# Will this change to a Trainium2 kernel pass its check?

The kernel runs 3 model parts in a row (pythia410, gru, glmedge) on the 8 cores of one Trainium2 chip. It is written with Tile and Bass and kept as a source tree under src/, which a build step joins into one file. The check builds it, runs it in the instruction-level simulator with the race detector on, and compares the outputs with a reference. The source before the change passes.

## The change

~~~diff
--- a/src/pythia410/attend.py
+++ b/src/pythia410/attend.py
@@ -13,30 +13,28 @@
             pairs.append((bank, pe.mark(pe.eng.matmul(bank.f32(n), m.qk[rows, h, ts], m.qk[rows, 2 + h, c * 512:c * 512 + n], start=True, stop=True))))
         for h, (bank, a) in enumerate(pairs):
             s, out = bank.f32(n), m.mx[:, j, h, c:c + 1]
-            dve.wait(a, m.nm_free[j], k.rest, before[h])
+            dve.wait(a, m.nm_free[j], m.nm_clear, k.rest, before[h])
             if c == 0 and not last:
                 b = dve.mark(dve.eng.tensor_reduce(out, s, axis=AX.X, op=ALU.max, negate=True))
             else:
                 first = m.mx[:, j, h, c - 1:c] if c else -FAR
                 mask = k.wide[:, 512 - n:512] if last else k.wide[:, 0:1].to_broadcast([P, n])
-                b = dve.mark(dve.eng.tensor_tensor_reduce(s, s, mask, -1.0, first, op0=ALU.add, op1=ALU.min, accum_out=m.nm[:, j, h:h + 1] if last else out))
+                b = dve.mark(dve.eng.tensor_tensor_reduce(s, s, mask, -1.0, first, op0=ALU.add, op1=ALU.min, accum_out=m.nm[:, j, 64 * (1 - h):64 * (1 - h) + 1] if last else out))
             bank.free = (b,)
             before[h] = m.nm_in[t] = b
         yield 0.03 + n * 0.0005
 def shift(L, m, k, ring, t):
     pe, dve, j, ts = L.pe, L.dve, t % 2, slice(t * P, (t + 1) * P)
     bank = ring.take(pe)
-    pe.wait(m.nm_in[t])
-    rows = [slice(64, 65), slice(0, 1)]
-    for h in range(2):
-        ins = turn(pe, bank.bf16(BF16, P)[rows[h], :], m.nm[:, j, h:h + 1], k.ident)
-    m.nm_free[j] = a = pe.mark(ins)
+    pe.wait(m.nm_in[t], m.nm_clear)
+    out = bank.bf16(BF16, P)[0:65, :]
+    m.nm_free[j] = a = pe.mark(turn(pe, out, m.nm[:, j, :], k.ident))
     dve.wait(a)
     for h in range(2):
-        ins = dve.eng.tensor_copy(m.qk[rows[h], h, ts], bank.bf16(BF16, P)[rows[h], :])
+        ins = dve.eng.tensor_copy(m.qk[0:1, 1, ts] if h else m.qk[64:65, 0, ts], out[0:1, :] if h else out[64:65, :])
     m.nm_in[t] = dve.mark(ins)
     bank.free = (m.nm_in[t],)
-    yield 0.14
+    yield 0.07
 def weights(L, m, k, ring, t):
     pe, act, ts = L.pe, L.act, slice(t * P, (t + 1) * P)
     for h in range(2):
@@ -45,7 +43,7 @@
             jn = min(4, t + 1 - j0)
             bank = ring.take(pe)
             s = bank.f32(jn, P)
-            pe.wait(m.nm_in[t], m.pick_in, k.rest)
+            pe.wait(m.nm_in[t], m.zeros_in, k.rest)
             for j in range(j0, j0 + jn):
                 ins = pe.eng.matmul(s[:, j - j0, :], m.qk[:, 2 + h, j * P:(j + 1) * P], m.qk[:, h, ts], start=True, stop=(j != t))
                 if j == t:
--- a/src/pythia410/loads.py
+++ b/src/pythia410/loads.py
@@ -1,7 +1,7 @@
 from src.common.names import P, bass
 from src.pythia410.config import CH
 def vectors(m, stream, i, part):
-    cols = ((("g_a", 0, 8), ("b_a", 8, 8)), (("g_m", 16, 8), ("b_m", 24, 8), ("b_up", 32, 4), ("b_o", 36, 1), ("b_down", 37, 1)))[part]
+    cols = ((("g_a", 0, 8), ("b_a", 8, 8)), (("g_m", 16, 8), ("b_m", 24, 8), ("b_up", 32, 4)), (("b_o", 36, 1), ("b_down", 37, 1)))[part]
     m.vec_in[part] = [stream.load(m.vecb[:, at:at + n], i[name].rearrange("(p k) -> p k", p=P)) for name, at, n in cols]
 def biases(m, stream, i):
     m.brow_in = [stream.load(m.brow[:, a, :], i[k].rearrange("(o p) -> o p", o=1)) for a, k in enumerate(("b_q", "b_k", "b_v"))]
--- a/src/pythia410/plan.py
+++ b/src/pythia410/plan.py
@@ -8,10 +8,10 @@
             ("vecb", (P, 38), BF16), ("vec", (P, 38), F32), ("cs", (P, 2, 8, NT), BF16), ("st", (P, 3, 2, 6), F32), ("mv", (P, 3, 2), F32), ("rs", (P, 3), F32),
             ("fr", (P, 2, 4, 16), F32), ("m4", (P, 2, 4, 4, 8), F32), ("qb", (P, 2, 4, 64), BF16),
             ("wdn", (P, 4, D), BF16), ("wo", (P, D), BF16), ("qk", (P, 4, T), BF16), ("va", (P, NT, 2, 65), BF16),
-            ("mx", (P, 2, 2, 4), F32), ("idle", (P, 1), F32), ("nm", (P, 2, 2), BF16), ("xs", (P, CHUNKS - 1, KT, 32), BF16, (0, 4)), ("pT", (P, 4, NT, P), BF16, (1, 5)), ("rc", (P, 2, 2), F32),
+            ("mx", (P, 2, 2, 4), F32), ("idle", (P, 1), F32), ("nm", (P, 2, 65), BF16), ("xs", (P, CHUNKS - 1, KT, 32), BF16, (0, 4)), ("pT", (P, 4, NT, P), BF16, (1, 5)), ("rc", (P, 2, 2), F32),
             ("mix", (P, 2, 2, 64), BF16), ("mixT", (P, 2, CH), BF16), ("hid", (P, 2, 4, CH), BF16),
             ("part", (P, CORES, CH), BF16, (1, 5)), ("recv", (P, CORES, CH), BF16),
-            ("xc", (P, NT, P), BF16), ("y0T", (P, CH), BF16), ("odd", (P, 4, P), BF16), ("rowsT", (P, 2, P), BF16),
+            ("xc", (P, NT, P), BF16), ("sum", (P, 4, P), F32), ("y0T", (P, CH), BF16), ("odd", (P, 4, P), BF16), ("rowsT", (P, 2, P), BF16),
             ("xg", (P, CORES, 512), BF16)]
 def place(arena, at):
     f, mid = arena.table("p", front(), at, (0, 4))
@@ -23,6 +23,6 @@
     m.xh_in, m.xh_done, m.x_in, m.xs_in, m.land_in, m.xT_in, m.xT_done, m.vec_in = {}, {}, {}, {}, {}, {0: [None] * 2}, {}, {}
     m.qb_free, m.qk_in, m.v_in, m.nm_in, m.nm_free, m.pT_in, m.pT_free = [None] * 2, {}, {}, {}, [None] * 2, {}, [None] * 4
     m.mix_free, m.mixT_in, m.mixT_free, m.hid_in, m.hid_free = [None] * 2, {}, [None] * 2, {}, [None] * 2
-    m.part_in, m.part_sent, m.mix_in, m.recv_in, m.y_read, m.rows_sent, m.xg_in = {}, [None] * 2, {}, {}, None, (), {}
+    m.part_in, m.part_sent, m.mix_in, m.recv_in, m.y_read, m.rows_sent, m.xg_in, m.sum_free = {}, [None] * 2, {}, {}, None, (), {}, None
     return m, mid, end
 
--- a/src/pythia410/prepare.py
+++ b/src/pythia410/prepare.py
@@ -3,20 +3,18 @@
 from src.common.pe import chain, turn
 from src.pythia410.config import KT, NT, T
 def zeros(L, m, k):
-    act = L.act
-    act.wait(k.rest)
+    pool = L.pool
     for i in range(4):
-        rows = slice(0, 64) if i % 2 else slice(64, P)
-        ins = act.eng.copy(m.qk[rows, i, :], k.wide[rows, 0:1].to_broadcast([64, T]))
-    m.zeros_in = act.mark(ins)
+        ins = pool.eng.memset(m.qk[0:64, i, :] if i % 2 else m.qk[64:P, i, :], 0.0)
+    pool.wait(pool.mark(ins))
+    for h in range(2):
+        ins = pool.eng.memset(m.qk[0:1, 3, :] if h else m.qk[64:65, 2, :], 1.0)
+    m.zeros_in = m.pick_in = pool.mark(ins)
 def constants(L, m, k):
+    m.nm_clear = L.pool.mark(L.pool.eng.memset(m.nm[:], 0.0))
     m.ones_in = L.pool.mark(L.pool.eng.memset(m.va[:, :, :, 64:65], 1.0))
-    L.act.wait(k.ready, m.zeros_in)
+    L.act.wait(k.ready)
     k.wide_in = L.act.mark(L.act.eng.copy(k.ident32[:], k.ident[:]))
-    for h in range(2):
-        row = slice(0, 1) if h else slice(64, 65)
-        ins = L.act.eng.copy(m.qk[row, 2 + h, :], k.ones[row, 0:1].to_broadcast([1, T]))
-    m.pick_in = L.act.mark(ins)
 def angles(L, m, k, ring):
     pe, dve = L.pe, L.dve
     bank = ring.take(pe)
@@ -45,7 +43,7 @@
 def up(L, m, ring):
     pe, dve = L.pe, L.dve
     dve.wait(*m.vec_in[1])
-    ready = dve.mark(dve.eng.tensor_copy(m.vec[:, 16:38], m.vecb[:, 16:38]))
+    ready = dve.mark(dve.eng.tensor_copy(m.vec[:, 16:36], m.vecb[:, 16:36]))
     bank = ring.take(pe)
     pe.wait(*m.vec_in[1], *m.wup_in)
     out = bank.f32(4)
@@ -54,7 +52,8 @@
     a = pe.mark(ins)
     dve.wait(a, ready)
     b = dve.mark(dve.eng.tensor_tensor(m.bup[:], out, m.vec[:, 32:36], op=ALU.add))
-    dve.eng.tensor_tensor(m.bout[:], m.vec[:, 36:37], m.vec[:, 37:38], op=ALU.add)
     bank.free = (b,)
     m.wup_ready = fold(L, [m.wup[:, j, :] for j in range(KT)], m.vec[:, 16:16 + KT], a, ready, act=2)
+    dve.wait(*m.vec_in[2])
+    dve.mark(dve.eng.tensor_tensor(m.bout[:], m.vecb[:, 36:37], m.vecb[:, 37:38], op=ALU.add))
 
--- a/src/pythia410/qkv.py
+++ b/src/pythia410/qkv.py
@@ -26,8 +26,8 @@
         for i in range(2):
             ins = turn(pe, tq[:, i, :], m.qb[:, j, 2 * i:2 * i + 2, :].rearrange("p h e -> p (h e)"), k.ident)
         m.qb_free[j] = b = pe.mark(ins)
-        act.wait(b, m.zeros_in)
-        dve.wait(b, m.zeros_in)
+        act.wait(b)
+        dve.wait(b)
         m.qk_in[t] = (act.mark(act.eng.copy(m.qk[0:64, 0:4:2, ts], tq[0:64])), dve.mark(dve.eng.tensor_copy(m.qk[64:P, 1:4:2, ts], tq[64:P])))
         bank.free = m.qk_in[t]
         yield 0.13
--- a/src/pythia410/total.py
+++ b/src/pythia410/total.py
@@ -1,25 +1,27 @@
-from src.common.names import ACT, ALU, BF16, CORES, P
-from src.common.pe import chain, turn
+from src.common.names import ALU, BF16, P
+from src.common.pe import turn
 def total(L, m, k, ring, X, Q, c, y0d):
-    pe, act, dve = L.pe, L.act, L.dve
+    pe, act, dve, pool = L.pe, L.act, L.dve, L.pool
     for j in range(2):
         t, ts = 2 * c + j, slice(j * P, (j + 1) * P)
         bank = ring.take(pe)
         s = bank.f32(P)
         pe.wait(m.xc_in)
-        pe.eng.matmul(s, m.xc[:, t, :], k.ident[:], start=True, stop=False)
-        pe.wait(m.recv_in[c][j])
-        a = pe.mark(chain(pe, s, [(k.ident[:], m.recv[:, i, ts]) for i in range(CORES)], first=False))
+        a = pe.mark(pe.eng.matmul(s, m.xc[:, t, :], k.ident[:], start=True, stop=True))
+        pool.wait(m.recv_in[c][j], m.sum_free)
+        b = pool.mark(pool.eng.tensor_tensor(m.sum[:], m.recv[:, 0:4, ts], m.recv[:, 4:8, ts], op=ALU.add))
+        for n in (2, 1):
+            pool.wait(b)
+            b = pool.mark(pool.eng.tensor_tensor(m.sum[:, 0:n], m.sum[:, 0:n], m.sum[:, n:2 * n], op=ALU.add))
+        dve.wait(a, b)
+        add = lambda out, cut: dve.mark(dve.eng.scalar_tensor_tensor(out, m.sum[:, 0, cut], m.bout[:], s[:, cut], op0=ALU.add, op1=ALU.add))
         if c < 4:
-            odd = slice(j * P // 2, (j + 1) * P // 2)
-            dve.wait(a)
-            o = dve.mark(dve.eng.tensor_scalar(m.odd[:, c, odd], s[:, 1:P:2], m.bout[:], None, op0=ALU.add))
-            m.xg_in[t], _ = X.odd.gather(m.xg[:, :, t * P // 2:(t + 1) * P // 2], m.odd[:, c, odd], "R p t -> S p R t", o)
-            act.wait(o)
-        act.wait(a, m.y_read)
-        y = act.mark(act.eng.activation(m.y0T[:, ts], s, ACT.Identity, bias=m.bout[:]))
+            o = add(m.odd[:, c, j * P // 2:(j + 1) * P // 2], slice(1, P, 2))
+            m.xg_in[t], _ = X.odd.gather(m.xg[:, :, t * P // 2:(t + 1) * P // 2], m.odd[:, c, j * P // 2:(j + 1) * P // 2], "R p t -> S p R t", o)
+        dve.wait(m.y_read)
+        y = m.sum_free = add(m.y0T[:, ts], slice(0, P))
         bank.free = (y,)
-        yield 0.6
+        yield 0.1
     bank = ring.take(pe)
     pe.wait(y)
     out = bank.bf16(BF16, 2, P)
--- a/src/schedule.py
+++ b/src/schedule.py
@@ -26,15 +26,15 @@
 def begin(w):
     L, S, Q, k, p, ring = w.L, w.S, w.Q, w.k, w.p, w.ring
     loads.own_tokens(p, S, w.pi, w.pid)
+    loads.vectors(p, S, w.pi, 1)
     loads.up_weights(p, S, w.pi)
-    loads.vectors(p, S, w.pi, 1)
+    loads.vectors(p, S, w.pi, 2)
     table(L, p, k)
     p.warmed = warm(L, ring, 3, p.xin[:, 1, 0:128], p.xin[:, 1, 0:512], *p.x_in[1])
     norm(L, p, k, 0)
     prepare.angles(L, p, k, ring)
     consts.rest(L, k)
     first(L, p, k, ring, 0)
-    prepare.zeros(L, p, k)
 def prepares(w):
     L, k, p, ring = w.L, w.k, w.p, w.ring
     prepare.qkv(L, p, k, ring)
@@ -42,6 +42,8 @@
     prepare.constants(L, p, k)
     yield 0.0
     prepare.up(L, p, ring)
+    yield 0.0
+    prepare.zeros(L, p, k)
     yield 0.0
 def others(w):
     L, k, v, g, e = w.L, w.k, w.v, w.g, w.e
@@ -142,7 +144,7 @@
     e_loads.out_weights(e, S, w.ei, p.xT_done[4])
     yield 0.0
 ORDER = (
-    ("L NPNPN FF N TP FF VV UU BB UU A O L BBBB T X",
+    ("L NPNPN FF N TPP FF VV UU BB UU A O L BBBB T X",
      "FF O BBBB UU B FF UU A XL BBBBBBBBBT",
      "VV O F BB F C BBBB UU FF BBBB C B UU A C LL BBBB G B GG BBBB",
      "X VVVV F B C B F M GGG C BBBBBBBB FF 0 T UU BBBB CO L B G BVB GG BVB 0 BVBBVBB",
@@ -151,7 +153,7 @@
      "G GG E 2 U C FF KK LL V C 1 U V 1 U V E U A B C 2 V G GG",
      "BBB EEE 2 BBB 1 V 2 KK LL 2 V EEEE G B GG 3 BBBBBB E KK L BB E BB 2 B E BB E 4 3 BB E E 3 BB 3 E 3 BB E E B 4 4 C 4 4"),
     ("CC EEE 3",),
-    ("W 4",),
+    ("4",),
 )
 def parts(w):
     chains = dict(P=prepares(w), N=norms(w.L, w.p, w.k, w.ring), F=fronts(w), V=maxima(w), U=ups(w), X=spreads(w), B=backs(w), C=close(w), T=late_sends(w), O=others(w), G=gru_steps(w), W=fillers(w), A=tables(w),
~~~

## Review

The change moves the zero fills to the Pool engine, drops waits on m.zeros_in in qkv.py, adds tiles sum and a wider nm, and reorders the schedule. What do the chain definitions in src/schedule.py show about where prepares stands against fronts?

~~~text
$ cat -n src/schedule.py | sed -n '1,80p'
1	from src.common import consts
2	from src.common.weave import play
3	from src.glmedge import attend as e_attend
4	from src.glmedge import loads as e_loads
5	from src.glmedge import prepare as e_prepare
6	from src.glmedge import project as e_project
7	from src.glmedge.output import output
8	from src.gru import loads as g_loads
9	from src.gru import mlp as g_mlp
10	from src.gru import prepare as g_prepare
11	from src.gru import steps
12	from src.gru.config import GROUPS
13	from src.pythia410 import attend, loads, prepare
14	from src.pythia410.down import down
15	from src.pythia410.ln import first, norm, norms, send, spread, warm
16	from src.pythia410.qkv import qkv
17	from src.pythia410.total import total
18	from src.pythia410.up import table, up
19	def first_loads(w):
20	    p, S, Q = w.p, w.S, w.Q
21	    loads.angles(p, S, w.pi)
22	    loads.vectors(p, S, w.pi, 0)
23	    loads.biases(p, S, w.pi)
24	    loads.first_tokens(p, Q, w.pi)
25	    loads.qkv_weights(p, Q, w.pi)
26	def begin(w):
27	    L, S, Q, k, p, ring = w.L, w.S, w.Q, w.k, w.p, w.ring
28	    loads.own_tokens(p, S, w.pi, w.pid)
29	    loads.up_weights(p, S, w.pi)
30	    loads.vectors(p, S, w.pi, 1)
31	    table(L, p, k)
32	    p.warmed = warm(L, ring, 3, p.xin[:, 1, 0:128], p.xin[:, 1, 0:512], *p.x_in[1])
33	    norm(L, p, k, 0)
34	    prepare.angles(L, p, k, ring)
35	    consts.rest(L, k)
36	    first(L, p, k, ring, 0)
37	    prepare.zeros(L, p, k)
38	def prepares(w):
39	    L, k, p, ring = w.L, w.k, w.p, w.ring
40	    prepare.qkv(L, p, k, ring)
41	    yield 0.0
42	    prepare.constants(L, p, k)
43	    yield 0.0
44	    prepare.up(L, p, ring)
45	    yield 0.0
46	def others(w):
47	    L, k, v, g, e = w.L, w.k, w.v, w.g, w.e
48	    g_loads.vectors(v, w.S, w.gi, w.pid)
49	    e_loads.vectors(v, w.S, w.ei)
50	    yield 0.0
51	    e_prepare.tables(L, e)
52	    e_loads.angles(e, w.S, w.ei)
53	    yield 0.0
54	    v.turn(L, w.ring.take(L.pe), k.ident, k.ready)
55	    yield from g_prepare.state(L, g, v, k, w.ring)
56	    yield from e_prepare.rotation(L, e, k)
57	def fronts(w):
58	    for c in range(5):
59	        yield from qkv(w.L, w.p, w.k, w.ring, c)
60	def maxima(w):
61	    for t in range(10):
62	        yield from attend.peaks(w.L, w.p, w.k, w.ring, t)
63	def spreads(w):
64	    for c in range(1, 5):
65	        yield from spread(w.L, w.p, c)
66	def ups(w):
67	    for c in range(5):
68	        yield from up(w.L, w.p, w.k, w.ring, c)
69	def tables(w):
70	    while True:
71	        table(w.L, w.p, w.k)
72	        yield 0.0
73	def fillers(w):
74	    while True:
75	        warm(w.L, w.ring, 2, w.k.ident[:], w.k.wide[:], w.k.rest)
76	        yield 0.5
77	def backs(w):
78	    L, p, k, ring = w.L, w.p, w.k, w.ring
79	    for c in range(5):
80	        front = [(f, t) for f in (attend.shift, attend.weights) for t in (2 * c, 2 * c + 1)]
~~~

The reading shows prepare.zeros last in begin, so the change moves it behind the second and third steps of prepares. Hazards to decide: shift writing row 64 of m.qk before the Pool fill, room for the sum tile, reuse of m.recv and m.sum, counts of the split load, and Pool order. What does the rest of src/schedule.py run between them?

~~~text
$ cat -n src/schedule.py | sed -n '77,156p'
77	def backs(w):
78	    L, p, k, ring = w.L, w.p, w.k, w.ring
79	    for c in range(5):
80	        front = [(f, t) for f in (attend.shift, attend.weights) for t in (2 * c, 2 * c + 1)]
81	        for f, t in sorted(front, key=lambda x: x[1]) if c == 4 else front:
82	            yield from f(L, p, k, ring, t)
83	        for t in (2 * c, 2 * c + 1):
84	            yield from attend.mix(L, p, k, ring, t)
85	        yield from attend.turn_mix(L, p, k, ring, c)
86	        yield from down(L, p, ring, w.X, c)
87	def late_sends(w):
88	    for c in range(1, 5):
89	        send(w.p, w.X, c, w.p.land_in.get(c - 1), *(w.p.recv_in[0] if c == 4 else ()))
90	        yield 0.0
91	def close(w):
92	    for c in range(5):
93	        yield from total(w.L, w.p, w.k, w.ring, w.X, w.Q, c, w.y0d)
94	def gru_steps(w):
95	    for s in range(8):
96	        yield from steps.drive(w.L, w.g, w.p.xg, w.p.xg_in, s)
97	        yield from steps.step(w.L, w.g, w.v, w.X, s)
98	def gru_rows(w, n):
99	    L, g, k, ring = w.L, w.g, w.k, w.ring
100	    yield from g_mlp.project(L, g, w.v, ring, w.X, w.p.odd, n)
101	    yield from g_mlp.center(L, g, k, ring, n)
102	    yield from g_mlp.widen(L, g, k, ring, w.X, n)
103	    yield from g_mlp.narrow(L, g, k, ring, w.X, w.Q, w.y1d[n], n)
104	    if n == 0:
105	        yield from g_mlp.first(L, g, k, ring, w.X, w.e.yg[:])
106	def glm_keys(w):
107	    for q in range(6):
108	        yield from e_prepare.keys(w.L, w.e, w.k, w.ring, q)
109	def glm(w):
110	    L, e, k, ring = w.L, w.e, w.k, w.ring
111	    yield from e_project.rms(L, e, w.v, k, ring, w.pid, w.g.yg_in)
112	    yield from e_project.project(L, e, ring)
113	    yield from e_project.rotate(L, e, k, ring)
114	    yield from e_attend.scores(L, e, k, ring)
115	    yield from e_attend.soft(L, e, k, ring)
116	    yield from e_attend.mix(L, e, ring, w.X)
117	    yield from output(L, e, k, ring, w.X, w.Q, w.pid, w.y2d)
118	def later_loads(w):
119	    S, p, g, e = w.S, w.p, w.g, w.e
120	    S.longest = 512
121	    loads.down_weights(p, S, w.pi)
122	    yield 0.0
123	    S.ahead = 8
124	    S.lane.wait(p.land_in[1])
125	    loads.columns(p, S, w.pi, w.pid)
126	    g_loads.recurrent(g, S, w.gi, w.pid)
127	    yield 0.0
128	    S.ahead = 4
129	    g_loads.mlp(g, S, w.gi)
130	    yield 0.0
131	    for q in range(6):
132	        e_loads.keys(e, S, w.ei, q)
133	        yield 0.0
134	        if q == 1:
135	            e_loads.kv_weights(e, S, w.ei)
136	            e_loads.values(e, S, w.ei)
137	            yield 0.0
138	            e_loads.q_weights(e, S, w.ei, 0, *p.xT_in[4], p.xT_done[3])
139	            yield 0.0
140	            e_loads.q_weights(e, S, w.ei, 1)
141	            yield 0.0
142	    e_loads.out_weights(e, S, w.ei, p.xT_done[4])
143	    yield 0.0
144	ORDER = (
145	    ("L NPNPN FF N TP FF VV UU BB UU A O L BBBB T X",
146	     "FF O BBBB UU B FF UU A XL BBBBBBBBBT",
147	     "VV O F BB F C BBBB UU FF BBBB C B UU A C LL BBBB G B GG BBBB",
148	     "X VVVV F B C B F M GGG C BBBBBBBB FF 0 T UU BBBB CO L B G BVB GG BVB 0 BVBBVBB",
149	     "00 BB U 0 G U C GG A X LL BBBB 1 C BBBB 0 0 BBBB C"),
150	    ("B GGG 1 BBBB 1 BBBBB FF",
151	     "G GG E 2 U C FF KK LL V C 1 U V 1 U V E U A B C 2 V G GG",
152	     "BBB EEE 2 BBB 1 V 2 KK LL 2 V EEEE G B GG 3 BBBBBB E KK L BB E BB 2 B E BB E 4 3 BB E E 3 BB 3 E 3 BB E E B 4 4 C 4 4"),
153	    ("CC EEE 3",),
154	    ("W 4",),
155	)
156	def parts(w):
~~~

For the missing order between the Pool fill of m.qk and shift on the vector engine, which lines of src/ use the Pool engine, its marks, or the names zeros_in, pick_in and ones_in?

~~~text
$ grep -rnE 'pool|zeros_in|pick_in|ones_in' src
src/main.py:69:                    getattr(w.X, n).settle(w.L.pool)
src/main.py:70:                w.L.pool.wait(*w.hello)
src/common/sections.py:16:    work = [lanes.pe, lanes.act, lanes.dve, lanes.pool]
src/common/sections.py:27:            done.setdefault((lanes.pool.sem, 1), []).append(ap)
src/common/names.py:8:ENGINES = {mybir.EngineType.PE: "pe", mybir.EngineType.Activation: "act", mybir.EngineType.DVE: "dve", mybir.EngineType.Pool: "pool", mybir.EngineType.SP: "sp"}
src/common/lanes.py:29:        for k, eng in (("pe", nc.tensor), ("act", nc.scalar), ("dve", nc.vector), ("pool", nc.gpsimd), ("sp", nc.sync)):
src/common/consts.py:5:    pool = L.pool
src/common/consts.py:6:    g = pool.eng
src/common/consts.py:7:    pool.wait(pool.mark(g.memset(k.ident[:], 0.0)))
src/common/consts.py:10:    k.ready = pool.mark(g.memset(k.ones[:], 1.0))
src/common/consts.py:12:    pool = L.pool
src/common/consts.py:13:    g = pool.eng
src/common/consts.py:14:    a = pool.mark(g.memset(k.mask[:], 0.0)), pool.mark(g.memset(k.wide[:], 0.0))
src/common/consts.py:16:    pool.wait(*a)
src/common/consts.py:19:    k.rest = pool.mark(ins)
src/common/exchange.py:3:        self.pool, self.depth, self.k = lanes.pool, depth, 0
src/common/exchange.py:11:        g, (turn, i) = self.pool.eng, divmod(self.k, self.depth)
src/common/exchange.py:13:        self.pool.wait(*after)
src/common/exchange.py:15:        self.pool.flag()
src/common/exchange.py:18:        inc = self.pool.eng.remote_dma_broadcast_local_sem_inc
src/common/exchange.py:24:    ins = lanes.pool.eng.remote_sem_update_broadcast(heard, told)
src/common/norms.py:4:    pool, n, lane = L.pool, v.shape[0], lane or L.dve
src/common/norms.py:9:    pool.wait(k.ready, lane.mark(ins))
src/common/norms.py:10:    return pool.mark(pool.eng.tensor_tensor(col, col, k.power[0:n, :], op=ALU.pow))
src/common/point.py:7:        self.pool, self.sp, self.section, self.open = lanes.pool, lanes.sp, 0, 0
src/common/point.py:11:        g, sent = self.pool.eng, self.sent[source]
src/common/point.py:14:        self.pool.wait(*after)
src/pythia410/rope.py:2:def rope(pool, m, t, j, ready):
src/pythia410/rope.py:3:    g = pool.eng
src/pythia410/rope.py:6:    pool.wait(ready, m.cs_in)
src/pythia410/rope.py:9:    x = pool.mark(ins)
src/pythia410/rope.py:10:    pool.wait(x)
src/pythia410/rope.py:12:    return pool.mark(g.tensor_tensor(m.qb[:, j, :, 8:16], m.m4[:, j, 2], m.m4[:, j, 3], op=ALU.add))
src/pythia410/prepare.py:11:    m.zeros_in = act.mark(ins)
src/pythia410/prepare.py:13:    m.ones_in = L.pool.mark(L.pool.eng.memset(m.va[:, :, :, 64:65], 1.0))
src/pythia410/prepare.py:14:    L.act.wait(k.ready, m.zeros_in)
src/pythia410/prepare.py:19:    m.pick_in = L.act.mark(ins)
src/pythia410/attend.py:48:            pe.wait(m.nm_in[t], m.pick_in, k.rest)
src/pythia410/attend.py:64:        pe.wait(m.pT_in[slot], m.v_in[t], m.ones_in)
src/pythia410/qkv.py:19:        ready.append((q, rope(L.pool, m, t, j, r)))
(52 lines in all)
~~~

The order text places two steps of F after the steps T and P where zeros now likely falls, and before V and B; rope.py marks on Pool. Does src/pythia410/qkv.py make the vector engine wait, through the tensor engine, on a Pool mark issued after the fill?

~~~text
$ cat -n src/pythia410/qkv.py | sed -n '1,40p'
1	from src.common.names import ALU, BF16, P
2	from src.common.pe import chain, turn
3	from src.pythia410.config import KT
4	from src.pythia410.rope import rope
5	def qkv(L, m, k, ring, c):
6	    pe, act, dve = L.pe, L.act, L.dve
7	    add, ready = dve.eng.tensor_tensor, []
8	    for j in range(2):
9	        t = 2 * c + j
10	        bank = ring.take(pe)
11	        pe.wait(m.xT_in[c][j], *m.wqkv_ready)
12	        a = pe.mark(chain(pe, bank.f32(3, P), [(m.xT[c % 2][:, i, j * P:(j + 1) * P], m.wqkv[:, :, i, :]) for i in range(KT)]))
13	        s = bank.f32(6, 64)
14	        dve.wait(a, m.qb_free[j], m.bqkv_in)
15	        r = dve.mark(add(m.fr[:, j], s[:, 0:4, 0:16], m.bqkv[:, 0:4, 0:16], op=ALU.add))
16	        q = dve.mark(add(m.qb[:, j, :, 16:64], s[:, 0:4, 16:64], m.bqkv[:, 0:4, 16:64], op=ALU.add))
17	        m.v_in[t] = dve.mark(add(m.va[:, t, :, 0:64], s[:, 4:6, :], m.bqkv[:, 4:6, :], op=ALU.add))
18	        bank.free = (m.v_in[t],)
19	        ready.append((q, rope(L.pool, m, t, j, r)))
20	        yield 1.5
21	    for j in range(2):
22	        t = 2 * c + j
23	        bank = ring.take(pe)
24	        pe.wait(*ready[j])
25	        tq, ts = bank.bf16(BF16, 2, P), slice(t * P, (t + 1) * P)
26	        for i in range(2):
27	            ins = turn(pe, tq[:, i, :], m.qb[:, j, 2 * i:2 * i + 2, :].rearrange("p h e -> p (h e)"), k.ident)
28	        m.qb_free[j] = b = pe.mark(ins)
29	        act.wait(b, m.zeros_in)
30	        dve.wait(b, m.zeros_in)
31	        m.qk_in[t] = (act.mark(act.eng.copy(m.qk[0:64, 0:4:2, ts], tq[0:64])), dve.mark(dve.eng.tensor_copy(m.qk[64:P, 1:4:2, ts], tq[64:P])))
32	        bank.free = m.qk_in[t]
33	        yield 0.13
~~~

For marks, self-waits and counts, what do the lanes in src/common/lanes.py do when wait is given None, a tuple of marks, or a load mark?

~~~text
$ cat -n src/common/lanes.py | sed -n '1,80p'
1	class Lane:
2	    def __init__(self, tc, eng, name, lanes):
3	        self.eng, self.sem, self.n, self.base, self.seen, self.last = eng, tc.alloc_semaphore(f"lane_{name}"), 0, 0, {}, -1
4	        self.marks, self.lanes, self.name = [], lanes, name
5	        lanes[self.sem.num] = self
6	    def mark(self, ins):
7	        at = int(ins.ins.name.split("-")[1])
8	        if at <= self.last:
9	            raise ValueError(f"{ins.ins.name} is marked behind I-{self.last}")
10	        self.last = at
11	        ins.then_inc(self.sem, 1)
12	        self.n += 1
13	        self.marks.append(at)
14	        return self.sem, self.n
15	    def flag(self):
16	        if self.n > self.base:
17	            self.wait((self.sem, self.n))
18	        return self.mark(self.eng.nop())
19	    def wait(self, *marks):
20	        for sem, n in filter(None, marks):
21	            if self.seen.get(sem.num, 0) < n:
22	                base = self.lanes[sem.num].base if sem.num in self.lanes else 0
23	                if n > base:
24	                    self.eng.wait_ge(sem, n - base)
25	                self.seen[sem.num] = n
26	class Lanes:
27	    def __init__(self, tc):
28	        nc, lanes = tc.nc, {}
29	        for k, eng in (("pe", nc.tensor), ("act", nc.scalar), ("dve", nc.vector), ("pool", nc.gpsimd), ("sp", nc.sync)):
30	            setattr(self, k, Lane(tc, eng, k, lanes))
~~~

For room and neighbours of the sum tile and the wider nm, what does src/pythia410/plan.py place, in which order and under which section spans?

~~~text
$ cat -n src/pythia410/plan.py | sed -n '1,40p'
1	from types import SimpleNamespace
2	from src.common.names import BF16, CORES, F32, P
3	from src.pythia410.config import CH, CHUNKS, D, KT, NT, T
4	def front():
5	    return [("land", (P, 3, CORES, KT, 32), BF16, (0, 3)), ("xT1", (P, KT, CH), BF16, (0, 3)), ("xT0", (P, KT, CH), BF16), ("wqkv", (P, 3, KT, P), BF16), ("wup", (P, KT, 512), BF16)]
6	def back():
7	    return [("bqkv", (P, 6, 64), F32), ("brow", (1, 3, P), BF16), ("bup", (P, 4), F32), ("bout", (P, 1), F32),
8	            ("vecb", (P, 38), BF16), ("vec", (P, 38), F32), ("cs", (P, 2, 8, NT), BF16), ("st", (P, 3, 2, 6), F32), ("mv", (P, 3, 2), F32), ("rs", (P, 3), F32),
9	            ("fr", (P, 2, 4, 16), F32), ("m4", (P, 2, 4, 4, 8), F32), ("qb", (P, 2, 4, 64), BF16),
10	            ("wdn", (P, 4, D), BF16), ("wo", (P, D), BF16), ("qk", (P, 4, T), BF16), ("va", (P, NT, 2, 65), BF16),
11	            ("mx", (P, 2, 2, 4), F32), ("idle", (P, 1), F32), ("nm", (P, 2, 2), BF16), ("xs", (P, CHUNKS - 1, KT, 32), BF16, (0, 4)), ("pT", (P, 4, NT, P), BF16, (1, 5)), ("rc", (P, 2, 2), F32),
12	            ("mix", (P, 2, 2, 64), BF16), ("mixT", (P, 2, CH), BF16), ("hid", (P, 2, 4, CH), BF16),
13	            ("part", (P, CORES, CH), BF16, (1, 5)), ("recv", (P, CORES, CH), BF16),
14	            ("xc", (P, NT, P), BF16), ("y0T", (P, CH), BF16), ("odd", (P, 4, P), BF16), ("rowsT", (P, 2, P), BF16),
15	            ("xg", (P, CORES, 512), BF16)]
16	def place(arena, at):
17	    f, mid = arena.table("p", front(), at, (0, 4))
18	    b, end = arena.table("p", back(), mid, (0, 5))
19	    b["csr"] = arena.place("p_csr", (NT, 2, 1024), BF16, at=arena.at("p_part"), life=(0, 0))
20	    b["xin"] = arena.place("p_xin", (P, 3, D), BF16, at=arena.at("p_pT"), life=(0, 0))
21	    m = SimpleNamespace(**f, **b)
22	    m.xT = [m.xT0, m.xT1]
23	    m.xh_in, m.xh_done, m.x_in, m.xs_in, m.land_in, m.xT_in, m.xT_done, m.vec_in = {}, {}, {}, {}, {}, {0: [None] * 2}, {}, {}
24	    m.qb_free, m.qk_in, m.v_in, m.nm_in, m.nm_free, m.pT_in, m.pT_free = [None] * 2, {}, {}, {}, [None] * 2, {}, [None] * 4
25	    m.mix_free, m.mixT_in, m.mixT_free, m.hid_in, m.hid_free = [None] * 2, {}, [None] * 2, {}, [None] * 2
26	    m.part_in, m.part_sent, m.mix_in, m.recv_in, m.y_read, m.rows_sent, m.xg_in = {}, [None] * 2, {}, {}, None, (), {}
27	    return m, mid, end
~~~

For the size limit and the spans of tiles, where in src/ are the arena, its top, and the places that call place defined and used?

~~~text
$ grep -rnE 'arena|Arena|place\(|recv_in|vec_in|y_read|sum_free|\.fillers|warm\(' src
src/main.py:5:from src.common.arena import SIZE, Arena
src/main.py:33:    with nc.sbuf_tensor("arena", [P, SIZE // 2], BF16), ExitStack() as stack:
src/main.py:34:        A = Arena(nc, base)
src/main.py:37:        w.p, _, at = p_plan.place(A, at)
src/main.py:38:        w.g, at = g_plan.place(A, at)
src/main.py:39:        w.e, at = e_plan.place(A, at)
src/main.py:40:        print("arena end", at, "of", SIZE)
src/gru/plan.py:12:def place(arena, at):
src/gru/plan.py:13:    t, end = arena.table("g", table(), at)
src/schedule.py:32:    p.warmed = warm(L, ring, 3, p.xin[:, 1, 0:128], p.xin[:, 1, 0:512], *p.x_in[1])
src/schedule.py:75:        warm(w.L, w.ring, 2, w.k.ident[:], w.k.wide[:], w.k.rest)
src/schedule.py:89:        send(w.p, w.X, c, w.p.land_in.get(c - 1), *(w.p.recv_in[0] if c == 4 else ()))
src/common/arena.py:4:class Arena:
src/common/arena.py:7:    def place(self, name, shape, dtype, at, life):
src/common/arena.py:21:            out[name] = self.place(f"{prefix}_{name}", shape, dtype, at, own[0] if own else life)
src/common/weave.py:2:    for letter in "".join(lines).replace(" ", ""):
src/pythia410/down.py:5:    m.recv_in[c] = [None] * 2
src/pythia410/down.py:22:                m.recv_in[c][j], m.part_sent[j] = X.part.swap(m.recv[:, :, ts], m.part[:, :, ts], "R p S t -> S p R t", m.part_in[c], m.xg_in.get(2 * c - 2 + j))
src/pythia410/total.py:11:        pe.wait(m.recv_in[c][j])
src/pythia410/total.py:19:        act.wait(a, m.y_read)
src/pythia410/total.py:28:    m.y_read = b = pe.mark(ins)
src/pythia410/plan.py:16:def place(arena, at):
src/pythia410/plan.py:17:    f, mid = arena.table("p", front(), at, (0, 4))
src/pythia410/plan.py:18:    b, end = arena.table("p", back(), mid, (0, 5))
src/pythia410/plan.py:19:    b["csr"] = arena.place("p_csr", (NT, 2, 1024), BF16, at=arena.at("p_part"), life=(0, 0))
src/pythia410/plan.py:20:    b["xin"] = arena.place("p_xin", (P, 3, D), BF16, at=arena.at("p_pT"), life=(0, 0))
src/pythia410/plan.py:23:    m.xh_in, m.xh_done, m.x_in, m.xs_in, m.land_in, m.xT_in, m.xT_done, m.vec_in = {}, {}, {}, {}, {}, {0: [None] * 2}, {}, {}
src/pythia410/plan.py:26:    m.part_in, m.part_sent, m.mix_in, m.recv_in, m.y_read, m.rows_sent, m.xg_in = {}, [None] * 2, {}, {}, None, (), {}
src/pythia410/ln.py:43:def warm(L, ring, n, w, x, *after):
src/pythia410/prepare.py:34:    dve.wait(*m.vec_in[0])
src/pythia410/prepare.py:37:    pe.wait(k.ready, *m.vec_in[0], *m.wqkv_in, *m.brow_in)
src/pythia410/prepare.py:47:    dve.wait(*m.vec_in[1])
src/pythia410/prepare.py:50:    pe.wait(*m.vec_in[1], *m.wup_in)
src/pythia410/loads.py:5:    m.vec_in[part] = [stream.load(m.vecb[:, at:at + n], i[name].rearrange("(p k) -> p k", p=P)) for name, at, n in cols]
src/build.py:3:The modules import each other as usual, by full path: "from src.common.arena import place", "from src.common import arena".
src/build.py:20:    return SRC.parent / (module.replace(".", "/") + ".py")
src/build.py:47:        self.prefix = "" if name == "src.main" else name.removeprefix("src.").replace(".", "_") + "__"
src/build.py:181:    def place(name):
src/build.py:186:                place(x)
src/build.py:191:            place(name)
(49 lines in all)
~~~

Both turn steps of chunk 0 wait on vector marks and ropes issued in the two F steps before zeros, so these waits close nothing there; wait skips None. For the room left, what are SIZE and the limits in the definition of the arena?

~~~text
$ grep -rnE 'arena end|SIZE|assert|raise|life|def |at \+|race|sbuf' src/common/arena.py
3:SIZE = 212800
5:    def __init__(self, nc, base):
7:    def place(self, name, shape, dtype, at, life):
9:        if at % 32 or at + size > SIZE:
10:            raise ValueError(f"{name}: bytes {at} to {at + size} of {SIZE}")
12:            if at < hi and lo < at + size and first <= life[1] and life[0] <= last:
13:                raise ValueError(f"{name} and {other} share bytes in one phase")
14:        self.regions.append((name, at, at + size, life))
15:        return self.nc.alloc_sbuf_tensor_at(name, [P, *shape[1:]] if shape[0] == P else list(shape), dtype, offset=self.base + at)
16:    def at(self, name):
18:    def table(self, prefix, rows, at, life=(0, 9)):
21:            out[name] = self.place(f"{prefix}_{name}", shape, dtype, at, own[0] if own else life)
22:            at += -(-prod(shape[1:]) * BYTES[dtype] // 32) * 32
~~~

For a hidden Pool wait between the fill and the first shift, what do the steps U of src/pythia410/up.py make the engines wait on?

~~~text
$ cat -n src/pythia410/up.py | sed -n '1,50p'
1	from src.common.names import ACT
2	from src.common.pe import chain
3	from src.pythia410.config import CH, KT
4	def table(L, m, k):
5	    L.act.wait(k.ready)
6	    L.act.eng.activation(m.idle[:], k.ones[:, 0:1], ACT.Exp)
7	def up(L, m, k, ring, c):
8	    pe, act = L.pe, L.act
9	    for h in range(4):
10	        bank = ring.take(pe)
11	        pe.wait(*m.xT_in[c], *m.wup_ready)
12	        m.xT_done[c] = pe.mark(chain(pe, bank.f32(CH), [(m.wup[:, i, h:512:4], m.xT[c % 2][:, i, :]) for i in range(KT)]))
13	        act.wait(m.xT_done[c], m.hid_free[c % 2])
14	        m.hid_in[c] = act.mark(act.eng.activation(m.hid[:, c % 2, h, :], bank.f32(CH), ACT.Gelu_apprx_tanh, bias=m.bup[:, h:h + 1]))
15	        bank.free = (m.hid_in[c],)
16	        yield 1.0
~~~

For the step rule of the order letters, which waits and yields stand in the files of src/?

~~~text
$ grep -rnE 'next\(|yield|\.wait\(|for letter|spaces|rstd|power' src
src/main.py:65:            rows, longest = next(parts)
src/main.py:70:                w.L.pool.wait(*w.hello)
src/main.py:72:            w.L.sp.wait((w.L.pe.sem, w.L.pe.n))
src/main.py:77:            w.L.sp.wait(*w.p.rows_sent, *w.g.rows_sent, *w.e.y2_sent)
src/gru/mlp.py:9:    pe.wait(m.h_in[s1], *m.wo_in)
src/gru/mlp.py:12:    dve.wait(done, v.ready, m.x1_free)
src/gru/mlp.py:16:    dve.wait(b)
src/gru/mlp.py:19:    yield 8 * (0.004 + rows * 0.00047)
src/gru/mlp.py:23:    pe.wait(m.xa_in[n], k.rest)
src/gru/mlp.py:25:    dve.wait(a)
src/gru/mlp.py:30:        act.wait(m.c_in[n][-1])
src/gru/mlp.py:33:    yield 8 * (0.004 + rows * 0.00047)
src/gru/mlp.py:37:    pe.wait(*m.c_in[n], *m.wup_ready)
src/gru/mlp.py:42:    yield 16 * (0.004 + rows * 0.00047)
src/gru/mlp.py:43:    pe.wait(m.sq_in[n])
src/gru/mlp.py:44:    root, r = yield from inverse_root(L, k, ring, [m.sq[:, j, i, :] for i in range(KT)], rows, EPS, m.rs)
src/gru/mlp.py:45:    act.wait(r, m.x1_free)
src/gru/mlp.py:48:    dve.wait(r, done)
src/gru/mlp.py:50:    act.wait(a, m.hid_sent)
src/gru/mlp.py:56:    yield rows * 0.0022
src/gru/mlp.py:62:    pe.wait(m.x1_in[n], k.ready, *m.wdn_in)
src/gru/mlp.py:64:    pe.wait(m.hg_in[n])
src/gru/mlp.py:66:    act.wait(a, *m.rows_sent)
src/gru/mlp.py:71:    yield 16 * 0.066
src/gru/mlp.py:75:    pe.wait(m.y1_in)
src/gru/mlp.py:77:    dve.wait(a)
src/gru/mlp.py:82:    yield 0.07
src/gru/steps.py:5:    pe.wait(m.bank_free, *m.win_in, xg_in[s])
src/gru/steps.py:9:    yield 0.8
src/gru/steps.py:13:    pe.wait(m.h_in[s], *m.wbk_in)
src/gru/steps.py:18:    yield 0.8
src/gru/steps.py:19:    act.wait(done, m.th_free, m.bh_in)
src/gru/steps.py:21:    dve.wait(t2)
src/gru/steps.py:23:    dve.wait(a)
src/gru/steps.py:25:    act.wait(a)
src/gru/steps.py:28:    dve.wait(z)
src/gru/steps.py:31:    dve.wait(n, m.th_free)
src/gru/steps.py:33:    dve.wait(w, kept, m.sent[s % 2])
src/gru/steps.py:37:    yield 0.0
src/gru/prepare.py:7:    dve.wait(v.ready)
(238 lines in all)
~~~

Arena.place compares each end with SIZE 212800 and refuses overlap in one phase; the function up in up.py names no Pool mark, while table there makes the scalar engine wait on k.ready. Does src/common/weave.py advance a chain exactly once for each letter, in text order?

~~~text
$ cat -n src/common/weave.py | sed -n '1,30p'
1	def play(chains, *lines):
2	    for letter in "".join(lines).replace(" ", ""):
3	        if next(chains[letter], None) is None:
4	            raise ValueError(f"no piece of {letter} is left")
~~~

For the room that sum and nm need below 212800 bytes, which tiles with which shapes and spans do the plan tables in src/ place?

~~~text
$ grep -rnE '\(P, .*(F32|BF16)\)?, ?\(?|place\(|CHUNKS? ?=|KT.*=|at = [0-9]|A\.at\(' src
src/main.py:37:        w.p, _, at = p_plan.place(A, at)
src/main.py:38:        w.g, at = g_plan.place(A, at)
src/main.py:39:        w.e, at = e_plan.place(A, at)
src/gru/config.py:2:STEPS, B, KT = 8, 64, 8
src/gru/mlp.py:29:        m.c_in[n].append(dve.mark(dve.eng.tensor_tensor(c, m.xa[:, j, half, 0:rows], bank.f32(rows).unsqueeze(1).to_broadcast([P, KT // 2, rows]), op=ALU.subtract)))
src/gru/mlp.py:65:    a = pe.mark(chain(pe, out, [(hg[:, i // 2, i % 2 * rows:(i % 2 + 1) * rows], m.wdn[:, i, :]) for i in range(2 * KT)], first=False))
src/gru/plan.py:6:    return [("win", (P, KT, 3, P), BF16), ("wbk", (P, KT, 3, P), BF16), ("wo", (P, KT, P), BF16), ("wup", (P, KT, 2 * P), BF16),
src/gru/plan.py:7:            ("wdn", (P, 2 * KT, P), BF16), ("bh", (P, 2), F32), ("h0", (B, 9, P), BF16), ("hT", (P, STEPS + 1, KT, B), BF16),
src/gru/plan.py:8:            ("th", (P, 2 * B), F32), ("mine", (P, 2, B), BF16), *gates, ("bup", (P, 2), F32),
src/gru/plan.py:9:            ("x1h", (P, STEPS * B), BF16), ("x1l", (P, STEPS * B), BF16), ("xa", (P, 2, KT, MOST), BF16), ("cc", (P, 2, KT, MOST), BF16),
src/gru/plan.py:10:            ("sq", (P, 2, KT, MOST), BF16), ("x1", (P, MOST), F32), ("rs", (P, 1), F32), ("hid", (P, 2 * MOST), BF16), ("hg", (P, 2, CORES, 2 * MOST), BF16),
src/gru/plan.py:11:            ("yT", (P, 48), BF16), ("rows", (P, P), BF16)]
src/gru/plan.py:12:def place(arena, at):
src/common/arena.py:7:    def place(self, name, shape, dtype, at, life):
src/common/arena.py:21:            out[name] = self.place(f"{prefix}_{name}", shape, dtype, at, own[0] if own else life)
src/common/weave.py:2:    for letter in "".join(lines).replace(" ", ""):
src/common/consts.py:3:    return [("ident", (P, P), BF16), ("ones", (P, P), BF16), ("avg", (P, P), BF16), ("mask", (P, P), BF16), ("wide", (P, 512), BF16), ("power", (P, 1), F32), ("ident32", (P, P), F32)]
src/common/vectors.py:5:    return [("rows", (P, P), BF16), ("col", (P, ROWS), F32), ("colb", (P, ROWS), BF16)]
src/pythia410/config.py:2:T, D, KT = 1280, 1024, 8
src/pythia410/config.py:5:CHUNKS = T // CH
src/pythia410/plan.py:5:    return [("land", (P, 3, CORES, KT, 32), BF16, (0, 3)), ("xT1", (P, KT, CH), BF16, (0, 3)), ("xT0", (P, KT, CH), BF16), ("wqkv", (P, 3, KT, P), BF16), ("wup", (P, KT, 512), BF16)]
src/pythia410/plan.py:7:    return [("bqkv", (P, 6, 64), F32), ("brow", (1, 3, P), BF16), ("bup", (P, 4), F32), ("bout", (P, 1), F32),
src/pythia410/plan.py:8:            ("vecb", (P, 38), BF16), ("vec", (P, 38), F32), ("cs", (P, 2, 8, NT), BF16), ("st", (P, 3, 2, 6), F32), ("mv", (P, 3, 2), F32), ("rs", (P, 3), F32),
src/pythia410/plan.py:9:            ("fr", (P, 2, 4, 16), F32), ("m4", (P, 2, 4, 4, 8), F32), ("qb", (P, 2, 4, 64), BF16),
src/pythia410/plan.py:10:            ("wdn", (P, 4, D), BF16), ("wo", (P, D), BF16), ("qk", (P, 4, T), BF16), ("va", (P, NT, 2, 65), BF16),
src/pythia410/plan.py:11:            ("mx", (P, 2, 2, 4), F32), ("idle", (P, 1), F32), ("nm", (P, 2, 2), BF16), ("xs", (P, CHUNKS - 1, KT, 32), BF16, (0, 4)), ("pT", (P, 4, NT, P), BF16, (1, 5)), ("rc", (P, 2, 2), F32),
src/pythia410/plan.py:12:            ("mix", (P, 2, 2, 64), BF16), ("mixT", (P, 2, CH), BF16), ("hid", (P, 2, 4, CH), BF16),
src/pythia410/plan.py:13:            ("part", (P, CORES, CH), BF16, (1, 5)), ("recv", (P, CORES, CH), BF16),
src/pythia410/plan.py:14:            ("xc", (P, NT, P), BF16), ("y0T", (P, CH), BF16), ("odd", (P, 4, P), BF16), ("rowsT", (P, 2, P), BF16),
src/pythia410/plan.py:16:def place(arena, at):
src/pythia410/plan.py:19:    b["csr"] = arena.place("p_csr", (NT, 2, 1024), BF16, at=arena.at("p_part"), life=(0, 0))
src/pythia410/plan.py:20:    b["xin"] = arena.place("p_xin", (P, 3, D), BF16, at=arena.at("p_pT"), life=(0, 0))
src/pythia410/prepare.py:41:    m.wqkv_ready = fold(L, [m.wqkv[:, :, j, :] for j in range(KT)], m.vec[:, 0:KT], ready, used=used)
src/pythia410/prepare.py:59:    m.wup_ready = fold(L, [m.wup[:, j, :] for j in range(KT)], m.vec[:, 16:16 + KT], a, ready, act=2)
src/build.py:20:    return SRC.parent / (module.replace(".", "/") + ".py")
src/build.py:47:        self.prefix = "" if name == "src.main" else name.removeprefix("src.").replace(".", "_") + "__"
src/build.py:181:    def place(name):
src/build.py:186:                place(x)
src/build.py:191:            place(name)
src/build.py:195:        where.append((len(out), name.replace(".", "/") + ".py"))
(54 lines in all)
~~~

Weave.py advances a chain once per letter, in text order, so zeros is the fourth P and both turns of chunk 0 follow it. The plan tables give the p and gru tiles, while the glm tiles and the end of the arena were not shown, so room stays open. Does the missing order between the Pool fill and shift decide the check?

## Verdict

1. The change moves the fills of m.qk from the scalar engine to Pool, as the fourth P, and drops m.zeros_in from the waits of qkv.py lines 29 and 30. Copies there write the other partition halves, so they do not overlap the fills.
2. shift writes row 64 of m.qk index 0 and row 0 of index 1, inside the filled halves. Before, the vector engine had waited on m.zeros_in in qkv.
3. Now shift waits on nm_in and m.nm_clear. nm_clear is marked in constants, the second P, ahead of the fills. weights waits on m.zeros_in, but in backs both shifts of chunk 0 precede it.
4. A Pool mark behind the fills could still order them. In the first order line two F steps (qkv.py yields at line 20) issue both ropes of chunk 0 before zeros. The two F after it are turns that wait on those ropes. peaks waits on k.rest and nm_clear, and the function up in up.py names no Pool mark. So nothing read orders the Pool memset before the first shift writes: the hazard fires.
5. The nm columns 64 and 0 land on rows 64 and 0 of the transpose, and the clear is waited for. The add into m.bout waits for the split load by vec_in[2]; the stream counts were not read and stay open.
6. sum adds 2048 bytes and nm 256 (32 to 288 after rounding); the arena end was not seen, so room stays open. Reuse of m.recv in total and Pool blocking also stay open, weighed as less likely than the race.

Forecast: data race.

## The check

~~~text
tile_stack_pythia410_gru_glmedge.py: 40 modules, 1408 lines
E   concourse.bass_interp.WorkerRaceCondition: Worker process crashed during simulation: 1 (exit code 1), 2 (exit code 1), 3 (exit code 1), 4 (exit code 1), 5 (exit code 1), 6 (exit code 1), 7 (exit code 1), 8 (exit code 1)
E   Worker 1 raised bass_rust.RaceCondition: Single-core race (core 0)
E   WRITE(timed_kernel/p_qk_124) without proper synchronization with prior op WRITE(timed_kernel/p_qk_124) which is Pool instruction #32, but this WRITE is only synchronized with Pool instructions through #31.
E   Prior Instruction I-520 :  PL Memset out=[dt.bfloat16@timed_kernel/p_qk_124_set+327680:[[5120, 64], [1, 1280]]] mode=Const constant=0  layer=timed_kernel
E   Current Instruction I-582 : DVE TensorCopy wait:S[lane_pe]>=26 out=[dt.bfloat16@timed_kernel/p_qk_124_set+327680:[[5120, 1], [1, 128]]] in=[dt.bfloat16@bank3_set+65536:[[1024, 1], [1, 128]]]  layer=timed_kernel
E   Prior WRITE AP: PhysicalAccessPattern(ap=[[5120, 64], [1, 1280]], offset=327680, dtype=dt.bfloat16, dynamic_ap_info=None, memref='timed_kernel/p_qk_124', memsetref='timed_kernel/p_qk_124_set', shape_register=None, bass_ap=None)
E   Current WRITE AP: PhysicalAccessPattern(ap=[[5120, 1], [1, 128]], offset=327680, dtype=dt.bfloat16, dynamic_ap_info=None, memref='timed_kernel/p_qk_124', memsetref='timed_kernel/p_qk_124_set', shape_register=None, bass_ap=None)
E   Shadow view of prior WRITE:316
E   Shadow view of current WRITE:382
E   Prior Instruction Traceback:
E     File "test_sim_stack_pythia410_gru_glmedge.py", line 1161, in test_tile_stack_pythia410_gru_glmedge
E       _rtest()
E     File "test_sim_stack_pythia410_gru_glmedge.py", line 867, in test_tile_stack_pythia410_gru_glmedge
E       _ret = tile_stack_pythia410_gru_glmedge_kernel(tc, ins, outs)
E     File "src/main.py:44, in tile_stack_pythia410_gru_glmedge_kernel
E       store(tc, w, schedule__parts(w), tensors)
E     File "src/main.py:65, in store
E       rows, longest = next(parts)
E     File "src/schedule.py:165, in schedule__parts
E       common_weave__play(chains, *lines)
E     File "src/common/weave.py:3, in common_weave__play
E       if next(chains[letter], None) is None:
E     File "src/schedule.py:46, in schedule__prepares
E       pythia410_prepare__zeros(L, p, k)
E     File "src/pythia410/prepare.py:8, in pythia410_prepare__zeros
E       ins = pool.eng.memset(m.qk[0:64, i, :] if i % 2 else m.qk[64:common_names__P, i, :], 0.0)
E   Current Instruction Traceback:
E     File "test_sim_stack_pythia410_gru_glmedge.py", line 1161, in test_tile_stack_pythia410_gru_glmedge
E       _rtest()
E     File "test_sim_stack_pythia410_gru_glmedge.py", line 867, in test_tile_stack_pythia410_gru_glmedge
E       _ret = tile_stack_pythia410_gru_glmedge_kernel(tc, ins, outs)
E     File "src/main.py:44, in tile_stack_pythia410_gru_glmedge_kernel
E       store(tc, w, schedule__parts(w), tensors)
E     File "src/main.py:65, in store
E       rows, longest = next(parts)
E     File "src/schedule.py:165, in schedule__parts
E       common_weave__play(chains, *lines)
E     File "src/common/weave.py:3, in common_weave__play
E       if next(chains[letter], None) is None:
E     File "src/schedule.py:84, in schedule__backs
...
E     File "src/pythia410/attend.py:34, in pythia410_attend__shift
E       ins = dve.eng.tensor_copy(m.qk[0:1, 1, ts] if h else m.qk[64:65, 0, ts], out[0:1, :] if h else out[64:65, :])
E   caused by RuntimeError: in instruction I-582: OpDebugInfo(OpDebugInfoData { op_name: None, tensorizer_id: None, filename: Some("tile_stack_pythia410_gru_glmedge.py"), lineno: Some(972), bass_funcname: Some("pythia410_attend__shift"), kernel_name: Some("test_tile_stack_pythia410_gru_glmedge:timed_kernel"), 
E   (The other workers' errors are in this exception's `raised`, and on stderr.)
1 failed
~~~

## Finding the cause

Yes, the missing order decides it: the detector names the Pool memset I-520 and the vector copy I-582 of shift at attend.py line 34, synchronised with Pool only through instruction 31. Where exactly does the wait stand in shift, and which rows of m.qk do peaks and weights read?

~~~text
$ cat -n src/pythia410/attend.py | sed -n '1,58p'
1	from src.common.names import ACT, ALU, AX, BF16, FAR, P
2	from src.common.pe import turn
3	from src.pythia410.config import SCALE
4	def peaks(L, m, k, ring, t):
5	    pe, dve, j, ts = L.pe, L.dve, t % 2, slice(t * P, (t + 1) * P)
6	    nk = (t + 1) * P
7	    n_c, before = -(-nk // 512), [None] * 2
8	    for c in range(n_c):
9	        n, last, pairs = min(512, nk - c * 512), c == n_c - 1, []
10	        for h in range(2):
11	            bank, rows = ring.take(pe), slice(64 * h, 64 * h + 64)
12	            pe.wait(*m.qk_in[t])
13	            pairs.append((bank, pe.mark(pe.eng.matmul(bank.f32(n), m.qk[rows, h, ts], m.qk[rows, 2 + h, c * 512:c * 512 + n], start=True, stop=True))))
14	        for h, (bank, a) in enumerate(pairs):
15	            s, out = bank.f32(n), m.mx[:, j, h, c:c + 1]
16	            dve.wait(a, m.nm_free[j], m.nm_clear, k.rest, before[h])
17	            if c == 0 and not last:
18	                b = dve.mark(dve.eng.tensor_reduce(out, s, axis=AX.X, op=ALU.max, negate=True))
19	            else:
20	                first = m.mx[:, j, h, c - 1:c] if c else -FAR
21	                mask = k.wide[:, 512 - n:512] if last else k.wide[:, 0:1].to_broadcast([P, n])
22	                b = dve.mark(dve.eng.tensor_tensor_reduce(s, s, mask, -1.0, first, op0=ALU.add, op1=ALU.min, accum_out=m.nm[:, j, 64 * (1 - h):64 * (1 - h) + 1] if last else out))
23	            bank.free = (b,)
24	            before[h] = m.nm_in[t] = b
25	        yield 0.03 + n * 0.0005
26	def shift(L, m, k, ring, t):
27	    pe, dve, j, ts = L.pe, L.dve, t % 2, slice(t * P, (t + 1) * P)
28	    bank = ring.take(pe)
29	    pe.wait(m.nm_in[t], m.nm_clear)
30	    out = bank.bf16(BF16, P)[0:65, :]
31	    m.nm_free[j] = a = pe.mark(turn(pe, out, m.nm[:, j, :], k.ident))
32	    dve.wait(a)
33	    for h in range(2):
34	        ins = dve.eng.tensor_copy(m.qk[0:1, 1, ts] if h else m.qk[64:65, 0, ts], out[0:1, :] if h else out[64:65, :])
35	    m.nm_in[t] = dve.mark(ins)
36	    bank.free = (m.nm_in[t],)
37	    yield 0.07
38	def weights(L, m, k, ring, t):
39	    pe, act, ts = L.pe, L.act, slice(t * P, (t + 1) * P)
40	    for h in range(2):
41	        slot = 2 * (t % 2) + h
42	        for j0 in range(0, t + 1, 4):
43	            jn = min(4, t + 1 - j0)
44	            bank = ring.take(pe)
45	            s = bank.f32(jn, P)
46	            pe.wait(m.nm_in[t], m.zeros_in, k.rest)
47	            for j in range(j0, j0 + jn):
48	                ins = pe.eng.matmul(s[:, j - j0, :], m.qk[:, 2 + h, j * P:(j + 1) * P], m.qk[:, h, ts], start=True, stop=(j != t))
49	                if j == t:
50	                    ins = pe.eng.matmul(s[:, j - j0, :], k.ident[:], k.mask[:], start=False, stop=True)
51	            a = pe.mark(ins)
52	            act.wait(a, m.pT_free[slot], *m.xh_done.values())
53	            m.pT_in[slot] = act.mark(act.eng.activation(m.pT[:, slot, j0:j0 + jn, :], s, ACT.Exp, scale=SCALE))
54	            bank.free = (m.pT_in[slot],)
55	            yield 0.06 * jn
56	def mix(L, m, k, ring, t):
57	    pe, dve, r = L.pe, L.dve, t % 2
58	    bank = ring.take(pe)
~~~

The wait of shift stands at attend.py line 32 and names the turn mark a alone; peaks reads the 64 rows that qkv fills, and weights already waits on m.zeros_in at line 46. Does a wait on the Pool fill at line 32 let the changed kernel pass?

The detector names two writes of m.qk index 0, row 64 up: the Pool memset I-520 (prepare.py line 8) and the vector copy I-582 (attend.py line 34, in shift), with nothing behind Pool instruction 31 waited for. The change moved the fills to Pool as the fourth P and dropped m.zeros_in from the vector wait in qkv.py line 30, which had also ordered the later shift writes. In shift the vector engine waits on the turn mark a, and the turn waits on nm_in and m.nm_clear, whose memset in constants is issued before the fills. The two turns of chunk 0 wait on ropes issued before zeros. weights waits on m.zeros_in, but backs runs it after both shifts of chunk 0, so the first shift copy is unordered with the fill.

~~~diff
--- a/src/pythia410/attend.py
+++ b/src/pythia410/attend.py
@@ -29,7 +29,7 @@
     pe.wait(m.nm_in[t], m.nm_clear)
     out = bank.bf16(BF16, P)[0:65, :]
     m.nm_free[j] = a = pe.mark(turn(pe, out, m.nm[:, j, :], k.ident))
-    dve.wait(a)
+    dve.wait(a, m.zeros_in)
     for h in range(2):
         ins = dve.eng.tensor_copy(m.qk[0:1, 1, ts] if h else m.qk[64:65, 0, ts], out[0:1, :] if h else out[64:65, :])
     m.nm_in[t] = dve.mark(ins)
~~~

The race on m.qk between the Pool memset and the vector copy of shift should go away, since the vector engine waits for the last Pool mark of zeros before it writes. The kernel likely passes; the reuse of m.recv by later swaps, read by Pool in total, is the part least proven.

~~~text
tile_stack_pythia410_gru_glmedge.py: 40 modules, 1408 lines
Relative error of output 0 in the simulator: 3.566e-03
Relative error of output 1 in the simulator: 4.822e-03
Relative error of output 2 in the simulator: 5.893e-03
1 passed
~~~

## Why

The change fills the halves of m.qk that the copies in qkv.py leave alone with Pool memsets in prepare.py, and drops m.zeros_in from the vector engine's wait in qkv.py. The vector copy in shift, in attend.py, writes row 64 of m.qk index 0, inside a filled half. It was synchronized with Pool only through instruction 31, while the memset is instruction 32, so the run raised RaceCondition for I-520 and I-582. With m.zeros_in added to the vector wait in shift and nothing else changed, the kernel passed. In these runs the copy in shift held where the vector engine had waited for the fill's mark, in qkv before the change and in shift after the repair, and failed where the fill was only issued earlier.

Read before the verdict: src/schedule.py:1-80, src/schedule.py:77-156, src/pythia410/qkv.py:1-40, src/common/lanes.py:1-80, src/pythia410/plan.py:1-40, src/pythia410/up.py:1-50, src/common/weave.py:1-30.
